# Will this change to a Trainium2 kernel pass its check?

The kernel runs 3 model parts in a row (sdxl, openelm, qwen317) on the 8 cores of one Trainium2 chip. It is written with Tile and Bass and kept as a source tree under src/, which a build step joins into one file. The check builds it, runs it in the instruction-level simulator with the race detector on, and compares the outputs with a reference. The source before the change passes.

## The change

~~~diff
--- a/src/sdxl/cross.py
+++ b/src/sdxl/cross.py
@@ -14,7 +14,7 @@
     for i in range(BLOCKS):
         inst = pe.eng.transpose(view[:, i, :], t["ckH"][:, 128 * i:128 * i + 128], t["ident"][:, :])
     n = pe.did(inst)
-    warm(s, 3, "rows")
+    warm(s, 6, "rows")
     return lambda: act.take(pe, n, t["ckT"][:], view)
 class Groups:
     def __init__(self, s):
@@ -71,45 +71,40 @@
         return lane, lane.take(s.pe, s.pe.did(inst), t["cmT"][:, cols, :], mp[:, 0:n, :])
 def attend(s):
     t, pe, act, dve, g = s.k.t, s.pe, s.act, s.dve, Groups(s)
-    q = g.queries(0, act), g.queries(1, dve)
+    own, theirs = t.pair_of("cross", "next"), t.pair_of("cross", "theirs")
+    q = [g.queries(0, act), g.queries(1, dve)]
+    s.ready(pe, pe.n, t["h2Sa"], t["h2Sb"])
     g.scores(0, q[0])
     g.softmax(0)
     g.scores(1, q[1])
     g.softmax(1)
-    sums, theirs = t.pair_of("cross", "next"), t.pair_of("cross", "theirs")
-    warm(s, 3, "cross")
-    q = [g.queries(2, dve)]
-    normed = [g.normalize(0)]
-    q.append(g.queries(3, dve))
+    q += g.queries(2, dve), g.queries(3, dve)
     s.ready(pe, pe.n, t["s_wcq"])
-    g.scores(2, q[0])
-    put = [g.turn(0, normed[0], act)]
-    g.scores(3, q[1])
-    normed.append(g.normalize(1))
-    g.softmax(2)
-    g.softmax(3)
-    put.append(g.turn(1, normed[1], dve))
-    w = lambda i: t["s_wco"][:, i % BLOCKS, :]
-    mix = lambda i: t["cmT"][:, i, :]
-    mixed = g.mix(0, put[0], dve), g.mix(1, put[1], dve)
-    normed += g.normalize(2), g.normalize(3)
-    for each, part, last in zip(mixed, (range(0, 3), range(3, 5)), (False, True)):
-        pe.wait(*each)
-        project(s, sums, mix, w, part, first=False, last=False)
-        if not last:
-            put.append(g.turn(2, normed[2], act))
-            put.append(g.turn(3, normed[3], dve))
+    for i in (2, 3):
+        g.scores(i, q[i])
+        g.softmax(i)
+    warm(s, 2, "cross")
+    normed = {i: g.normalize(i) for i in (0, 2, 3)}
+    put = {2: g.turn(2, normed[2], act), 3: g.turn(3, normed[3], dve)}
+    normed[1] = g.normalize(1)
     mixed = g.mix(2, put[2], act), g.mix(3, put[3], dve)
+    put |= {0: g.turn(0, normed[0], act), 1: g.turn(1, normed[1], dve)}
+    mix, w = (lambda i: t["cmT"][:, i, :]), (lambda i: t["s_wco"][:, i % BLOCKS, :])
     for each in mixed:
         pe.wait(*each)
     counts = project(s, theirs, mix, w, range(BLOCKS, 2 * BLOCKS))
     for b, lane in enumerate((act, dve)):
         out = t[f"coS{b}"]
         s.ready(lane, lane.take(pe, counts[b], out[:], theirs[:, b, 0:320]), out)
+    for i in range(2):
+        pe.wait(*mixed[i])
+    for each in [g.mix(0, put[0], act), g.mix(1, put[1], dve)]:
+        pe.wait(*each)
+    project(s, own, mix, w, range(BLOCKS), first=False, last=False)
 def run(k):
     with section(k, "cross") as s:
         attend(s)
-        s.finished(s.pe, "h2Sa", "h2Sb", "h2Ra", "h2Rb", "ckT", "cqT", "cP", "cPT", "cmT", "cvH", "s_wco", "ident", *k.pair)
+        s.finished(s.pe, "h2Ra", "h2Rb", "ckT", "cqT", "cP", "cPT", "cmT", "cvH", "s_wco", "ident", *k.pair)
         s.seal(s.act, s.dve)
         s.finished(s.act, "stc", "cP", "cPT", "cmT", "cqT", "epsc", *k.pair)
         s.finished(s.dve, "stc", "cP", "cPT", "cmT", "cqT", *k.pair)
--- a/src/sdxl/plan.py
+++ b/src/sdxl/plan.py
@@ -7,7 +7,7 @@
     "rows": [("sums", (0, 1), ()), ("spread", (2, 3, 4, 5), ()), ("vectors", (7,), ()), ("small", (2,), ("spread",)),
              ("turned", (3, 2), ("spread", "small")), ("keys_turned", (7,), ("vectors",)), ("next", (4, 5), ("spread",)), ("spare", (6,), ())],
     "cross": [("next", (4, 5), ()), ("queries", (6, 7, 6, 7), ()), ("spare", (3,), ()), ("scores", (0, 1, 2, 3), ("spare",)),
-              ("turned", (0, 1, 2, 3), ("scores",)), ("mixed", (6, 7, 6, 7), ("queries",)), ("theirs", (0, 1), ("turned",))],
+              ("turned", (0, 1, 2, 3), ("scores",)), ("mixed", (6, 7, 6, 7), ("queries",)), ("theirs", (2, 3), ("turned",))],
     "ffn": [("spare", (7,), ()), ("ring", tuple(range(8)), ("spare",))],
     "sum": [("sums", (6, 7), ()), ("spare", (4,), ())],
 }
--- a/src/sdxl/rows.py
+++ b/src/sdxl/rows.py
@@ -46,7 +46,7 @@
         n = add_partial(s, sums)
         def ahead():
             add_partial(s, again, last=False)
-            warm(s, 1, "rows")
+            warm(s, 3, "rows")
         norm(s, sums, n, 0, t["c_xn"], (t["h2Sa"], t["h2Sb"]), ahead=ahead, beside=lambda: cross.turn_keys(s, copied))
         s.finished(s.pe, "opR0", "opR1", "sumF", "xr", "turnX", "rows6", "lanes2", "ident", "pair2", "ckH", "c_xn", "stl", "vstage1", *k.pair)
         s.seal(s.act, s.dve)
~~~

## Review

The diff reorders attend in src/sdxl/cross.py, moves the PSUM pair named theirs to banks 2 and 3, and ends h2Sa and h2Sb early through s.ready. Which waits do queries, scores, softmax, normalize, turn and mix each take and hand on in lines 1 to 80 of the file before the change?

~~~text
$ cat -n src/sdxl/cross.py | sed -n '1,80p'
1	from src.common.arena import BF16
2	from src.common.exchange import to_sibling
3	from src.common.fold import project
4	from src.common.order import section
5	from src.common.softmax import divide, exponentials, minus_max
6	from src.common.warm import warm
7	from src.sdxl.config import BLOCKS, ROWS_SENT, SCALE
8	GROUPS = ((0, 0, 3), (0, 3, 2), (1, 0, 3), (1, 3, 2))
9	TILES = [kk for piece in (ROWS_SENT[0] + ROWS_SENT[1], ROWS_SENT[2]) for kk in piece]
10	def turn_keys(s, free):
11	    t, pe, act = s.k.t, s.pe, s.act
12	    pe.wait(s.dve, free)
13	    view = t.bank("rows", "keys_turned").bitcast(BF16).rearrange("p (k n) -> p k n", k=8)[:, 0:BLOCKS, :]
14	    for i in range(BLOCKS):
15	        inst = pe.eng.transpose(view[:, i, :], t["ckH"][:, 128 * i:128 * i + 128], t["ident"][:, :])
16	    n = pe.did(inst)
17	    warm(s, 3, "rows")
18	    return lambda: act.take(pe, n, t["ckT"][:], view)
19	class Groups:
20	    def __init__(self, s):
21	        self.s, st = s, s.k.t["stc"]
22	        self.nmax, self.tot, self.inv = st[:, 0:10], st[:, 10:20], st[:, 20:30]
23	        self.scored, self.exps = {}, {}
24	    def blocks(self, g):
25	        side, first, n = GROUPS[g]
26	        return slice(BLOCKS * side + first, BLOCKS * side + first + n)
27	    def rows(self, side, kk):
28	        c, j = kk // 5, kk % 5
29	        return self.s.k.t[("h2S", "h2R")[side] + "ab"[j // 3]][:, c, j % 3, :]
30	    def queries(self, g, lane):
31	        s, t, (side, first, n) = self.s, self.s.k.t, GROUPS[g]
32	        ps = t.bank("cross", "queries", g).rearrange("p (b n) -> p b n", b=8)
33	        for b in range(n):
34	            for kk in TILES:
35	                col = 128 * (first + b)
36	                inst = s.pe.eng.matmul(ps[:, b, :], t["s_wcq"][:, kk, col:col + 128], self.rows(side, kk), start=kk == TILES[0], stop=kk == TILES[-1])
37	        return lane, lane.take(s.pe, s.pe.did(inst), t["cqT"][:, self.blocks(g), :], ps[:, 0:n, :], SCALE)
38	    def scores(self, g, ready):
39	        s, t, (_, first, n) = self.s, self.s.k.t, GROUPS[g]
40	        s.pe.wait(*ready)
41	        ps, at = t.bank("cross", "scores", g).rearrange("p (b n) -> p b n", b=4), self.blocks(g).start
42	        for b in range(n):
43	            for p in range(2):
44	                rows = slice(64 * p, 64 * p + 64)
45	                inst = s.pe.eng.matmul(ps[rows, b, :], t["cqT"][rows, at + b, :], t["ckT"][rows, first + b, :], start=True, stop=True)
46	        self.scored[g] = ps, s.pe.did(inst)
47	    def softmax(self, g):
48	        t, (_, _, n), cols = self.s.k.t, GROUPS[g], self.blocks(g)
49	        ps, m = self.scored[g]
50	        m = minus_max(self.s, m, ps[:, 0:n, :], self.nmax[:, cols])
51	        self.exps[g] = exponentials(self.s, m, [ps[:, b, :] for b in range(n)], [t["cP"][:, b, :] for b in range(cols.start, cols.stop)],
52	                                    self.nmax[:, cols], self.tot[:, cols])
53	    def normalize(self, g):
54	        t, cols = self.s.k.t, self.blocks(g)
55	        return self.s.dve, divide(self.s, self.exps[g], [t["cP"][:, b, :] for b in range(cols.start, cols.stop)], self.tot[:, cols], self.inv[:, cols])
56	    def turn(self, g, ready, lane):
57	        s, t, n, cols = self.s, self.s.k.t, GROUPS[g][2], self.blocks(g)
58	        s.pe.wait(*ready)
59	        pt = t.bank("cross", "turned", g).bitcast(BF16).rearrange("p (b n) -> p b n", b=8)
60	        for b in range(n):
61	            inst = s.pe.eng.transpose(pt[:, b, :], t["cP"][:, cols.start + b, :], t["ident"][:, :])
62	        return lane, lane.take(s.pe, s.pe.did(inst), t["cPT"][:, cols, :], pt[:, 0:n, :])
63	    def mix(self, g, ready, lane):
64	        s, t, (_, first, n), cols = self.s, self.s.k.t, GROUPS[g], self.blocks(g)
65	        s.pe.wait(*ready)
66	        mp = t.bank("cross", "mixed", g).rearrange("p (b n) -> p b n", b=8)
67	        for b in range(n):
68	            for p in range(2):
69	                col = 128 * (first + b) + 64 * p
70	                inst = s.pe.eng.matmul(mp[64 * p:64 * p + 64, b, :], t["cvH"][:, col:col + 64], t["cPT"][:, cols.start + b, 64 * p:64 * p + 64], start=True, stop=True)
71	        return lane, lane.take(s.pe, s.pe.did(inst), t["cmT"][:, cols, :], mp[:, 0:n, :])
72	def attend(s):
73	    t, pe, act, dve, g = s.k.t, s.pe, s.act, s.dve, Groups(s)
74	    q = g.queries(0, act), g.queries(1, dve)
75	    g.scores(0, q[0])
76	    g.softmax(0)
77	    g.scores(1, q[1])
78	    g.softmax(1)
79	    sums, theirs = t.pair_of("cross", "next"), t.pair_of("cross", "theirs")
80	    warm(s, 3, "cross")
~~~

In cross.py:38-71 scores, turn and mix wait on the passed lane count, and turn 2 and 3 share banks with the new theirs. The diff also moves warm on the cross spare bank 3 behind scores(3), whose bank is also 3. Hazards named: warm against softmax(3) in bank 3, theirs in banks 2 and 3, early end of h2Sa and h2Sb. Which columns does warm write, and with what wait?

~~~text
$ cat -n src/common/warm.py | sed -n '1,30p'
1	def warm(s, n, stage, use="spare", cut=1):
2	    ident, width = s.k.t["ident"], 4 // cut
3	    moving = ident[:, :].unsqueeze(1).broadcast_to([128, width, 128])
4	    bank = s.k.t.bank(stage, use)[:, 0:128 * width]
5	    for _ in range(n * cut):
6	        s.pe.eng.matmul(bank, ident[:, :], moving, start=True, stop=True)
~~~

warm.py:2-6 takes columns 0 to 511 of the bank (width 4 times 128 at the default cut of 1), starts afresh and contains no wait. cross.py:49-52 sends the scores bank to minus_max and exponentials. Which engines read that bank there, and does the code make the tensor engine wait for either of them?

~~~text
$ cat -n src/common/softmax.py | sed -n '1,40p'
1	from src.common.kernel import Act, Alu, AX
2	def minus_max(s, n, ps, out):
3	    s.dve.wait(s.pe, n)
4	    return s.dve.did(s.dve.eng.tensor_reduce(out=out, in_=ps, axis=AX.X, op=Alu.max, negate=True))
5	def exponentials(s, n, ps, P, nmax, tot):
6	    s.act.wait(s.dve, n)
7	    for b, (src, out) in enumerate(zip(ps, P)):
8	        n = s.act.did(s.act.eng.activation(out, src, Act.Exp, bias=nmax[:, b:b + 1], accum_out=tot[:, b:b + 1]))
9	    return n
10	def divide(s, n, P, tot, inv):
11	    dve = s.dve
12	    dve.wait(s.act, n)
13	    dve.wait(dve, dve.did(dve.eng.reciprocal(inv, tot)))
14	    for b, out in enumerate(P):
15	        n = dve.did(dve.eng.tensor_scalar(out=out, in0=out, scalar1=inv[:, b:b + 1], scalar2=None, op0=Alu.mult))
16	    return n
~~~

cross.py obtains PSUM through t.bank and t.pair_of, of which the diff itself uses pair_of, while warm.py:4 goes through t.bank as well. Where are bank and pair_of defined, and where are the stages' bank lists turned into tiles that might order a second use of bank 3?

~~~text
$ grep -rnE 'def (bank|pair_of|ready|finished|wait|take|did|seal)\b|psum|PSUM|BANKS' src
src/sdxl/cross_kv.py:25:    def take(self):
src/sdxl/plan.py:2:BANKS = {
src/qwen317/plan.py:2:BANKS = {
src/schedule.py:12:    for table in (s_plan.BANKS, e_plan.BANKS, q_plan.BANKS):
src/common/arena.py:10:        self.pair = [nc.alloc_psum_tensor(f"pair{i}", [128, 2, 512], F32) for i in range(4)]
src/common/arena.py:21:    def bank(self, stage, use, i=0):
src/common/arena.py:23:    def pair_of(self, stage, use, i=0):
src/common/banks.py:5:    def take(self):
src/common/order.py:9:    def did(self, inst):
src/common/order.py:13:    def wait(self, lane, n=None):
src/common/order.py:24:    def take(self, pe, n, out, src, scale=None):
src/common/order.py:33:    def ready(self, lane, n, *tensors):
src/common/order.py:35:    def finished(self, lane, *tensors):
src/common/order.py:48:    def seal(self, *lanes):
src/openelm/plan.py:2:BANKS = {
~~~

softmax.py:3-8 shows dve reducing the scores bank and act reading it through exp, each after a wait on a producer; no pe wait stands there. The grep places the waits in src/common/order.py. Do take, ready or finished add a wait on pe, and what does ready do to h2Sa and h2Sb in the diff's early call?

~~~text
$ cat -n src/common/order.py | sed -n '1,75p'
1	from contextlib import contextmanager
2	from concourse import mybir
3	class Lane:
4	    def __init__(self, name, eng, sem):
5	        self.name, self.eng, self.sem = name, eng, sem
6	        self.start()
7	    def start(self):
8	        self.n, self.seen = 0, {}
9	    def did(self, inst):
10	        inst.then_inc(self.sem, 1)
11	        self.n += 1
12	        return self.n
13	    def wait(self, lane, n=None):
14	        n = lane.n if n is None else n
15	        if self.seen.get(lane.name, 0) < n:
16	            self.eng.wait_ge(lane.sem, n)
17	            self.seen[lane.name] = n
18	    def copy(self, out, src, scale=None):
19	        if self.name == "act":
20	            return self.did(self.eng.copy(out, src) if scale is None else self.eng.activation(out, src, mybir.ActivationFunctionType.Copy, scale=scale))
21	        if scale is None:
22	            return self.did(self.eng.tensor_copy(out, src))
23	        return self.did(self.eng.tensor_scalar(out=out, in0=src, scalar1=scale, scalar2=None, op0=mybir.AluOpType.mult))
24	    def take(self, pe, n, out, src, scale=None):
25	        self.wait(pe, n)
26	        return self.copy(out, src, scale)
27	class Section:
28	    def __init__(self, k, done):
29	        self.k, self.done, self.last, self.sealed = k, done, [], []
30	        self.pe, self.act, self.dve, self.pool = (k.lanes[n] for n in ("pe", "act", "dve", "pool"))
31	        for lane in k.lanes.values():
32	            lane.start()
33	    def ready(self, lane, n, *tensors):
34	        self.done.setdefault((lane.sem, n), []).extend(t[:] for t in tensors)
35	    def finished(self, lane, *tensors):
36	        self.last.append((lane, [self.k.t[t] if isinstance(t, str) else t for t in tensors]))
37	    def early(self, lane, *parts):
38	        for part in parts:
39	            if lane.name == "act":
40	                lane.did(lane.eng.copy(part, self.k.t["epsc"][0:part.shape[0], 0:1]))
41	            else:
42	                lane.did(lane.eng.memset(part, 0.0))
43	        lane.wait(lane)
44	    def touch(self, bank, *tensors):
45	        for t in tensors:
46	            col = self.k.t[t][:, 0, 0:1]
47	            self.pe.eng.matmul(bank[0:1, 0:1], col, col, start=True, stop=True)
48	    def seal(self, *lanes):
49	        self.sealed += lanes
50	    def close(self):
51	        for lane in self.sealed:
52	            mark = self.k.t["seal_" + lane.name]
53	            lane.did(lane.eng.copy(mark[:], self.k.t["epsc"][0:1, 0:1]) if lane.name == "act" else lane.eng.memset(mark[:], 0.0))
54	            self.finished(lane, mark)
55	        for lane, tensors in self.last:
56	            self.ready(lane, lane.n, *tensors)
57	@contextmanager
58	def section(k, name):
59	    done = {}
60	    with k.tc.tile_critical(name=name, done=done):
61	        s = Section(k, done)
62	        yield s
63	        s.close()
~~~

The same grep places bank and pair_of in src/common/arena.py lines 21 and 23 and the PSUM allocation in line 10. Are these fixed tensors without Tile slots?

~~~text
$ cat -n src/common/arena.py | sed -n '1,60p'
1	from concourse import mybir
2	F32, BF16 = mybir.dt.float32, mybir.dt.bfloat16
3	SLAB = 212480
4	SIZE = {F32: 4, BF16: 2}
5	class Arena:
6	    def __init__(self, nc, steps):
7	        self.nc, self.steps, self.regions, self.at, self.uses = nc, steps, [], {}, {}
8	        slab = nc.alloc_sbuf_tensor("arena", [128, SLAB // 4], F32)
9	        self.base = nc.lookup_mloc(slab).addr
10	        self.pair = [nc.alloc_psum_tensor(f"pair{i}", [128, 2, 512], F32) for i in range(4)]
11	    def plan_banks(self, table):
12	        for stage, uses in table.items():
13	            holder = {}
14	            for use, banks, leaving in uses:
15	                for q in banks:
16	                    assert holder.get(q, use) in (use, *leaving), f"{stage}: {use} takes bank {q} of {holder[q]}"
17	                    holder[q] = use
18	            self.uses[stage] = {use: banks for use, banks, _ in uses}
19	    def banks(self, stage, use):
20	        return [self.pair[q // 2][:, q % 2, :] for q in self.uses[stage][use]]
21	    def bank(self, stage, use, i=0):
22	        return self.banks(stage, use)[i]
23	    def pair_of(self, stage, use, i=0):
24	        a, b = self.uses[stage][use][2 * i:2 * i + 2]
25	        assert a % 2 == 0 and b == a + 1
26	        return self.pair[a // 2]
27	    def place(self, name, offset, shape, dtype, first, last):
28	        size = SIZE[dtype]
29	        for n in shape[1:]:
30	            size *= n
31	        a, b = self.steps.index(first), self.steps.index(last)
32	        assert a <= b and name not in self.at, f"{name}: {first} comes after {last}, or a name used twice"
33	        assert offset % 32 == 0 and offset + size <= SLAB, f"{name}: [{offset}, {offset + size}) does not fit"
34	        for other, lo, hi, c, d in self.regions:
35	            clash = offset < hi and lo < offset + size and a <= d and c <= b
36	            assert not clash, f"{name} and {other} share bytes while both are live"
37	        self.regions.append((name, offset, offset + size, a, b))
38	        self.at[name] = self.nc.alloc_sbuf_tensor_at(name, list(shape), dtype, offset=self.base + offset)
39	    def place_all(self, table):
40	        for row in table:
41	            self.place(*row)
42	    def __getitem__(self, name):
43	        return self.at[name]
~~~

order.py:9-43 adds waits through wait, take and early alone, and ready merely records tensors at a count; arena.py:10-26 returns fixed PSUM views. No line read orders warm behind softmax(3). A second hazard is that the own product now comes last on pe with last=False. Does project count that product, and where is it defined?

~~~text
$ grep -rnE . src/common/fold.py
1:from src.common.arena import BF16
2:from src.common.kernel import Act, Alu
3:from src.common.warm import warm
4:def halves(ap):
5:    return ap.rearrange("p (a n) -> p a n", a=2)
6:def start_from(s, pair, resid, ident, bias):
7:    for b in range(2):
8:        s.pe.eng.matmul(pair[:, b, 0:320], ident[:, :], resid[:, 320 * b:320 * b + 320], start=True, stop=False)
9:    add_row(s, pair, bias)
10:def add_row(s, pair, row, alone=False):
11:    for b in range(2):
12:        inst = s.pe.eng.matmul(pair[:, b, 0:320], s.k.t["lanes2"][:, :], row[:, 320 * b:320 * b + 320], start=alone, stop=alone)
13:    return s.pe.did(inst)
14:def project(s, pair, lhs, w, steps, first=True, last=True):
15:    pe, counts = s.pe, []
16:    for b in range(2):
17:        for i in steps:
18:            for c in range(2):
19:                col = 640 * c + 320 * b
20:                inst = pe.eng.matmul(pair[64 * c:64 * c + 64, b, 0:320], lhs(i), w(i)[:, col:col + 320],
21:                                     start=first and i == steps[0], stop=last and i == steps[-1])
22:        if last:
23:            counts.append(pe.did(inst))
24:    return counts
25:PIECES = ((0, 3), (3, 5))
26:def layer_norm(s, pair, n, gain, bias, xg, xn, st, small, stage, eps, ahead=None, beside=None):
27:    k, pe, act, dve = s.k, s.pe, s.act, s.dve
28:    bn, mom, tot = st[:, 0:12].rearrange("p (a b) -> p a b", b=6), st[:, 12:14], st[:, 14:18]
29:    ahead() if ahead else warm(s, 5, stage)
30:    for b in range(2):
31:        dve.wait(pe, n[b])
32:        m = dve.did(dve.eng.bn_stats(out=bn[:, b, :], in_=pair[:, b, 0:320]))
33:    dve.wait(dve, m)
34:    dve.wait(dve, dve.did(dve.eng.bn_aggr(out=mom, in_=bn)))
35:    m = dve.did(dve.eng.scalar_tensor_tensor(out=mom[:, 1:2], in0=mom[:, 0:1], scalar=mom[:, 0:1], in1=mom[:, 1:2], op0=Alu.mult, op1=Alu.add))
36:    pe.wait(dve, m)
37:    m = pe.did(pe.eng.matmul(small[:, 0:2], k.t["pair2"][:, :], mom, start=True, stop=True))
38:    put = beside() if beside else warm(s, 6, stage)
39:    dve.wait(pe, m)
40:    dve.wait(dve, dve.did(dve.eng.tensor_copy(tot[:, 0:2], small[:, 0:2])))
(60 lines in all)
~~~

The unwaited warm in bank 3 found in cross.py and warm.py would appear as a write by pe against reads by dve and act. Where does the library describe how the simulator's race detector treats PSUM accesses by different engines, by ordering or by overlap in time?

~~~text
$ grep -rnE '[Rr]ace.?[Dd]etect|data race|happens.before' docs
(library or docs, not printed)
~~~

fold.py:20-24 increments for project only if last is true, so the diff's closing own product gains no count there. The docs grep pointed to memories/02-psum.md lines 189 and 206: unordered use of one bank and quadrant by two engines is reported whatever the bytes. What did the old tail of attend run last on pe, and does anything count after it?

~~~text
$ cat -n src/sdxl/cross.py | sed -n '79,120p'
79	    sums, theirs = t.pair_of("cross", "next"), t.pair_of("cross", "theirs")
80	    warm(s, 3, "cross")
81	    q = [g.queries(2, dve)]
82	    normed = [g.normalize(0)]
83	    q.append(g.queries(3, dve))
84	    s.ready(pe, pe.n, t["s_wcq"])
85	    g.scores(2, q[0])
86	    put = [g.turn(0, normed[0], act)]
87	    g.scores(3, q[1])
88	    normed.append(g.normalize(1))
89	    g.softmax(2)
90	    g.softmax(3)
91	    put.append(g.turn(1, normed[1], dve))
92	    w = lambda i: t["s_wco"][:, i % BLOCKS, :]
93	    mix = lambda i: t["cmT"][:, i, :]
94	    mixed = g.mix(0, put[0], dve), g.mix(1, put[1], dve)
95	    normed += g.normalize(2), g.normalize(3)
96	    for each, part, last in zip(mixed, (range(0, 3), range(3, 5)), (False, True)):
97	        pe.wait(*each)
98	        project(s, sums, mix, w, part, first=False, last=False)
99	        if not last:
100	            put.append(g.turn(2, normed[2], act))
101	            put.append(g.turn(3, normed[3], dve))
102	    mixed = g.mix(2, put[2], act), g.mix(3, put[3], dve)
103	    for each in mixed:
104	        pe.wait(*each)
105	    counts = project(s, theirs, mix, w, range(BLOCKS, 2 * BLOCKS))
106	    for b, lane in enumerate((act, dve)):
107	        out = t[f"coS{b}"]
108	        s.ready(lane, lane.take(pe, counts[b], out[:], theirs[:, b, 0:320]), out)
109	def run(k):
110	    with section(k, "cross") as s:
111	        attend(s)
112	        s.finished(s.pe, "h2Sa", "h2Sb", "h2Ra", "h2Rb", "ckT", "cqT", "cP", "cPT", "cmT", "cvH", "s_wco", "ident", *k.pair)
113	        s.seal(s.act, s.dve)
114	        s.finished(s.act, "stc", "cP", "cPT", "cmT", "cqT", "epsc", *k.pair)
115	        s.finished(s.dve, "stc", "cP", "cPT", "cmT", "cqT", *k.pair)
116	def exchange_rows(k):
117	    to_sibling(k, [(k.t["h2R" + x], k.t["h2S" + x]) for x in "ab"])
118	def exchange_sums(k):
119	    to_sibling(k, [(k.t[f"coR{b}"], k.t[f"coS{b}"]) for b in range(2)])
~~~

The uncounted own product leaves the fate of its inputs open. Which stage steps do cmT and s_wco have, and which other source lines name h2Sa and h2Sb after the early release?

~~~text
$ grep -rnE 'h2S|"cmT"|s_wco' src
src/sdxl/cross.py:29:        return self.s.k.t[("h2S", "h2R")[side] + "ab"[j // 3]][:, c, j % 3, :]
src/sdxl/cross.py:71:        return lane, lane.take(s.pe, s.pe.did(inst), t["cmT"][:, cols, :], mp[:, 0:n, :])
src/sdxl/cross.py:92:    w = lambda i: t["s_wco"][:, i % BLOCKS, :]
src/sdxl/cross.py:93:    mix = lambda i: t["cmT"][:, i, :]
src/sdxl/cross.py:112:        s.finished(s.pe, "h2Sa", "h2Sb", "h2Ra", "h2Rb", "ckT", "cqT", "cP", "cPT", "cmT", "cvH", "s_wco", "ident", *k.pair)
src/sdxl/cross.py:114:        s.finished(s.act, "stc", "cP", "cPT", "cmT", "cqT", "epsc", *k.pair)
src/sdxl/cross.py:115:        s.finished(s.dve, "stc", "cP", "cPT", "cmT", "cqT", *k.pair)
src/sdxl/cross.py:117:    to_sibling(k, [(k.t["h2R" + x], k.t["h2S" + x]) for x in "ab"])
src/sdxl/rows.py:50:        norm(s, sums, n, 0, t["c_xn"], (t["h2Sa"], t["h2Sb"]), ahead=ahead, beside=lambda: cross.turn_keys(s, copied))
src/sdxl/plan.py:23:    ("s_wco", 72960, [128, 5, 1280], BF16, "setup", "s_rows"),
src/sdxl/plan.py:65:    ("cmT", 187392, [128, 10, 64], BF16, "s_rows", "s_rows"),
src/schedule.py:40:        stream.go("gate1", "up0", sent=["h2Sa", "h2Sb"])
~~~

cross.py:102-115 shows that theirs closed pe's work with a count, while the diff puts the uncounted own product last; plan.py:23 and 65 end s_wco and cmT at s_rows. schedule.py:40 sends gate1 against h2Sa and h2Sb. Which loads and sections follow cross there?

~~~text
$ cat -n src/schedule.py | sed -n '8,62p'
8	         "q_in", "q_ag", "q_ffn", "q_rs", "q_sum", "end"]
9	def plan(k):
10	    for table in (consts.REGIONS, s_plan.REGIONS, e_plan.REGIONS, q_plan.REGIONS):
11	        k.t.place_all(table)
12	    for table in (s_plan.BANKS, e_plan.BANKS, q_plan.BANKS):
13	        k.t.plan_banks(table)
14	    return Stream(k, s_loads.loads(k) | e_loads.loads(k) | q_loads.loads(k))
15	def q(what, a, b):
16	    return [f"q_{what}{i}" for i in range(a, b)]
17	def run(k):
18	    stream = plan(k)
19	    with k.tc.manual_schedule():
20	        setup.load_first(k)
21	        stream.go("x", "qkv")
22	        with section(k, "constants") as s:
23	            consts.make(s)
24	        stream.go("ckv", "wo")
25	        setup.load_rows(k)
26	        stream.go("wcq", "wco")
27	        qkv.run(k)
28	        qkv.exchange(k)
29	        with attn.exchange(k) as send_next:
30	            setup.load(k)
31	            attn.run(k)
32	            send_next()
33	            with section(k, "sums") as s:
34	                consts.make_sums(s)
35	        stream.go("gate0", sent=["opS0", "opS1a", "opS1b", "ckvS"])
36	        cross_kv.halves(k)
37	        rows.first(k)
38	        cross.exchange_rows(k)
39	        cross.run(k)
40	        stream.go("gate1", "up0", sent=["h2Sa", "h2Sb"])
41	        cross.exchange_sums(k)
42	        rows.last(k)
43	        ffn.gather(k)
44	        setup.burst(k, "small_tables", k.pool, tables.small_loads(k))
45	        stream.go("up1", "down0", "down1", "e_qkv", "e_wo0", "e_wo1", "e_wo2", sent=["h3Sab"])
46	        ffn.run(k)
47	        ffn.exchange(k)
48	        hand_over.finish(k)
49	        stream.go("e_gate", "e_up", *q("gate", 0, 2), sent=["rsS0", "rsS1", "rsS2", "rsS3a", "rsS3b"])
50	        with e_qkv.exchange(k):
51	            hand_over.run(k)
52	        stream.go("e_down", *q("gate", 2, 4), sent=["e_kvS"])
53	        hand_over.send_out(k)
54	        e_attn.run(k)
55	        e_ffn.gather(k)
56	        stream.go(*q("gate", 4, 8), *q("up", 0, 5), sent=["e_hS"])
57	        hand_over.store_out(k)
58	        with e_ffn.exchange(k):
59	            e_ffn.run(k)
60	        stream.go(*q("up", 5, 8), *q("down", 0, 1), sent=["e_rsS0", "e_rsS1a", "e_rsS1b"])
61	        q_intake.run(k)
62	        q_ffn.gather(k)
~~~

The same grep shows that s_wco begins at 72960 and cmT at 187392 in src/sdxl/plan.py. Which tensors of later steps take those bytes, so that a writer could be released by a pe count that leaves out the own product, and where do the h2S halves lie?

~~~text
$ cat -n src/sdxl/plan.py | sed -n '14,80p'
14	REGIONS = [
15	    ("s_wq", 0, [128, 10, 320], BF16, "setup", "s_self"),
16	    ("s_wk", 6400, [128, 10, 320], BF16, "setup", "s_self"),
17	    ("s_wv", 12800, [128, 10, 320], BF16, "setup", "s_self"),
18	    ("s_wckv", 19200, [128, 2, 16, 160], BF16, "setup", "s_self"),
19	    ("s_wo", 29440, [128, 3, 1280], BF16, "setup", "s_self"),
20	    ("opS0", 47360, [128, 1280], BF16, "s_self", "s_mix"),
21	    *((f"opS1{c}", 49920 + 1280 * i, [128, 640], BF16, "s_self", "s_mix") for i, c in enumerate("ab")),
22	    ("s_wcq", 60160, [128, 10, 640], BF16, "setup", "s_rows"),
23	    ("s_wco", 72960, [128, 5, 1280], BF16, "setup", "s_rows"),
24	    ("s_wg", 0, [128, 10, 640], BF16, "s_mix", "s_ffn"),
25	    ("s_wu", 12800, [128, 10, 640], BF16, "s_mix", "s_ffn"),
26	    ("s_wdn", 111360, [128, 5, 1280], BF16, "s_mix", "s_ffn"),
27	    ("stl", 132352, [128, 20], F32, "s_rows", "s_rows"),
28	    ("resid", 133376, [128, 640], F32, "s_oproj", "end"),
29	    ("rows6", 166912, [2, 6, 640], BF16, "setup", "s_rows"),
30	    ("row_down", 135936, [2, 640], BF16, "setup", "e_in"),
31	    ("norm4", 161792, [128, 4, 640], BF16, "s_rows", "s_rows"),
32	    ("xg", 199680, [128, 640], F32, "s_rows", "s_rows"),
33	    *((f"opR{m}", 37120 + 2560 * m, [128, 1280], BF16, "s_self", "s_oproj") for m in range(2)),
34	    ("ckR", 141312, [128, 8, 160], BF16, "s_self", "s_rows"),
35	    ("cvR", 143872, [128, 8, 160], BF16, "s_self", "s_rows"),
36	    ("h3Ra", 146432, [128, 8, 192], BF16, "s_ag", "s_ffn"),
37	    ("h3Rb", 149504, [128, 8, 192], BF16, "s_ag", "s_ffn"),
38	    ("h3Rc", 152576, [128, 8, 256], BF16, "s_ag", "s_ffn"),
39	    ("rsRa", 156672, [128, 3840], BF16, "s_rs", "e_in"),
40	    ("rsRb", 164352, [128, 1280], BF16, "s_rs", "e_in"),
41	    ("y0R", 166912, [128, 8, 640], BF16, "s_ffn", "end"),
42	    *((f"x{j}", 156672 + 2560 * j, [128, 1280], BF16, "setup", "s_self") for j in range(2)),
43	    *((f"xn{j}", 161792 + 2560 * j, [128, 1280], BF16, "s_self", "s_self") for j in range(2)),
44	    ("st1", 132608, [128, 64], F32, "s_self", "s_self"),
45	    ("st2", 132864, [128, 30], F32, "s_self", "s_self"),
46	    ("hT", 177152, [128, 10, 256], BF16, "s_self", "s_self"),
47	    *((name, a, [128, 2, 256], BF16, "s_self", "s_self") for name, a in (("qT", 187392), ("kTo", 188928), ("kTr", 190464))),
48	    *((name, a, [64, 256], BF16, "s_self", "s_self") for name, a in (("qT2", 188416), ("kTo2", 189952), ("kTr2", 191488))),
49	    ("vo", 192000, [128, 2, 320], BF16, "s_self", "s_self"),
50	    ("vr", 193280, [128, 2, 320], BF16, "s_self", "s_self"),
51	    ("P", 194560, [128, 4, 512], BF16, "s_self", "s_self"),
52	    ("PT", 198656, [128, 3, 4, 256], BF16, "s_self", "s_self"),
53	    ("mixS", 52480, [128, 3, 256], BF16, "setup", "s_self"),
54	    ("xr", 204800, [128, 640], BF16, "setup", "s_oproj"),
55	    ("mem", 111360, [128, 2048], BF16, "setup", "s_self"),
56	    ("memT", 115456, [128, 16, 128], BF16, "s_self", "s_self"),
57	    ("ckvS", 146432, [128, 320], BF16, "s_self", "s_mix"),
58	    ("ckT", 179712, [128, 5, 128], BF16, "s_rows", "s_rows"),
59	    ("c_xn", 182272, [128, 640], BF16, "s_rows", "s_rows"),
60	    *((f"{n}H", 90880 + 1280 * i, [128, 640], BF16, "s_oproj", "s_rows") for i, n in enumerate(("ck", "cv"))),
61	    *((f"h2{x}a", 85760 + 1280 * i, [128, 2, 3, 64], BF16, "s_rows", "s_rows") for i, x in enumerate("SR")),
62	    *((f"h2{x}b", 86528 + 1280 * i, [128, 2, 2, 64], BF16, "s_rows", "s_rows") for i, x in enumerate("SR")),
63	    *((f"co{x}{b}", 88320 + 640 * (2 * i + b), [128, 320], BF16, "s_rows", "s_rows") for i, x in enumerate("SR") for b in range(2)),
64	    ("cqT", 186112, [128, 10, 64], BF16, "s_rows", "s_rows"),
65	    ("cmT", 187392, [128, 10, 64], BF16, "s_rows", "s_rows"),
66	    ("cP", 194560, [128, 10, 128], BF16, "s_rows", "s_rows"),
67	    ("cPT", 197120, [128, 10, 128], BF16, "s_rows", "s_rows"),
68	    ("stc", 132864, [128, 32], F32, "s_rows", "s_rows"),
69	    ("f_xn", 177152, [128, 640], BF16, "s_rows", "s_rows"),
70	    ("h3Sab", 139776, [128, 2, 3, 64], BF16, "s_rows", "s_ag"),
71	    ("h3Sc", 140544, [128, 2, 2, 64], BF16, "s_rows", "s_ag"),
72	    ("hid", 187392, [128, 5, 512], BF16, "s_ffn", "s_ffn"),
73	    ("gel", 192512, [128, 2, 512], BF16, "s_ffn", "s_ffn"),
74	    *((f"rsS{m}", 194560 + 2560 * m, [128, 1280], BF16, "s_ffn", "s_rs") for m in range(3)),
75	    *((f"rsS3{c}", 202240 + 1280 * i, [128, 640], BF16, "s_ffn", "s_rs") for i, c in enumerate("ab")),
76	    ("y0", 204800, [128, 640], BF16, "e_in", "end"),
77	]
~~~

schedule.py:39-42 shows gate1 and up0 after cross and then exchange_sums and rows.last; plan.py:22-23 and 61-65 places h2S at 85760 and 86528, s_wco at 72960, cmT at 187392, and plan.py:72 places hid again at 187392. Does the check report warm in bank 3 against the reads by dve and act in softmax(3)?

## Verdict

1. The diff moves the cross call of warm, lowered from 3 to 2, from before scores(2) and scores(3) to directly after softmax(3), moves theirs to banks 2 and 3, puts the own product last and releases h2Sa and h2Sb early.
2. Bank 3 fires. plan.py gives bank 3 to spare and to scores(3). warm.py:4-6 overwrites columns 0-511 with no wait. scores(3) holds two blocks of 128 columns there. softmax.py:3-8 has dve reduce them and act exponentiate them. cross.py:38-52 leaves pe without a wait between scores(3) and warm; turn(2), which waits for dve, comes after it. The old warm stood before scores(3). arena.py:10-26 gives fixed views and order.py:13-17 adds just the explicit waits. plan_banks checks its table, not the call order.
3. theirs closes: turn(2) and turn(3) are copied by act and dve, mix(2) and mix(3) wait for those counts (cross.py:62-65), and theirs follows.
4. Mixed banks 6 and 7 close: the diff waits for mixed[i] before mix(0) and mix(1).
5. h2S closes for pe: queries(0) and queries(1) are its side-0 readers (cross.py:8, 29), counted at cross.py:37.
6. The own product uses last=False, and fold.py:22-23 gives it no count, so the close in order.py:55-56 omits its reads of cmT and s_wco. Whether a later writer meets them stays open; likely secondary.
7. Deadlock: the new pe, act and dve order shows no cycle. Step 2 weighs most: a data race.

Forecast: data race.

## The check

~~~text
tile_stack_sdxl_openelm_qwen317.py: 41 modules, 1823 lines
E   concourse.bass_interp.WorkerRaceCondition: Worker process crashed during simulation: 1 (exit code 1), 2 (exit code 1), 3 (exit code 1), 4 (exit code 1), 5 (exit code 1), 6 (exit code 1), 7 (exit code 1), 8 (exit code 1)
E   Worker 1 raised bass_rust.PsumBankConflict: PSUM bank conflict (core 0): DVE READ(pair1) and the earlier PE WRITE(pair1) both use PSUM bank 3, partitions 0-31, and nothing orders them: the earlier instruction is PE instruction #514 and engine DVE is only synchronized with PE instructions through #512. Two engines may not access one 2048-byte PSUM bank within the same 32-partition quadrant at the same time, reads included and whether or not their bytes overlap (here partitions 0-127 on PE and 0-127 on DVE): the bank is one single-ported RAM per partition and the hardware does not arbitrate. On trn2 the NEFF runs to completion and NRT reports TRAINIUM_NC_ERROR_TYPE_PSUM_COLLISION (NRT_EXEC_COMPLETED_WITH_ERR, code 1004), a colliding read can return corrupted data and a colliding Activation or DVE write is mostly dropped; measured for every pairing of a PE write, an Activation read or write and a DVE read or write in one block, clean across quadrants and across banks. Order the two with a semaphore wait, or put them on different banks. (neuron-cc's scheduler fences such pairs, in a 
E   Prior Instruction I-4579 :  PE Matmult out=[dt.float32@pair1_set+512:[[1024, 128], [1, 512]]] in=[dt.bfloat16@timed_kernel/ident_94_set:[[128, 128], [0, 4], [1, 128]], dt.bfloat16@timed_kernel/ident_94_set:[[128, 128], [1, 128]]] start_tensor_calc=True stop_tensor_calc=True tile_size=(128, 128) tile_position=(0, 0)  layer=timed_kernel
E   Current Instruction I-4574 : DVE TensorReduce wait:S[lane_pe]>=71 out=[dt.float32@timed_kernel/stc_178_set+8:[[32, 128], [1, 2]]] in=[dt.float32@pair1_set+512:[[1024, 128], [128, 2], [1, 128]]] op=AluOpType.max axis=AxisListType.X negate=True  update:S[lane_dve]++1 layer=timed_kernel
E   Prior WRITE AP: PhysicalAccessPattern(ap=[[1024, 128], [1, 512]], offset=512, dtype=dt.float32, dynamic_ap_info=None, memref='pair1', memsetref='pair1_set', shape_register=None, bass_ap=None)
E   Current READ AP: PhysicalAccessPattern(ap=[[1024, 128], [128, 2], [1, 128]], offset=512, dtype=dt.float32, dynamic_ap_info=None, memref='pair1', memsetref='pair1_set', shape_register=None, bass_ap=None)
E   Prior Instruction Traceback:
E     File "test_sim_stack_sdxl_openelm_qwen317.py", line 1161, in test_tile_stack_sdxl_openelm_qwen317
E       _rtest()
E     File "test_sim_stack_sdxl_openelm_qwen317.py", line 867, in test_tile_stack_sdxl_openelm_qwen317
E       _ret = tile_stack_sdxl_openelm_qwen317_kernel(tc, ins, outs)
E     File "src/main.py:14, in tile_stack_sdxl_openelm_qwen317_kernel
E       schedule__run(common_kernel__Kernel(tc, ins, outs, schedule__STEPS))
E     File "src/schedule.py:39, in schedule__run
E       sdxl_cross__run(k)
E     File "src/sdxl/cross.py:106, in sdxl_cross__run
E       sdxl_cross__attend(s)
E     File "src/sdxl/cross.py:86, in sdxl_cross__attend
E       common_warm__warm(s, 2, "cross")
E     File "src/common/warm.py:6, in common_warm__warm
E       s.pe.eng.matmul(bank, ident[:, :], moving, start=True, stop=True)
E   Current Instruction Traceback:
E     File "test_sim_stack_sdxl_openelm_qwen317.py", line 1161, in test_tile_stack_sdxl_openelm_qwen317
E       _rtest()
E     File "test_sim_stack_sdxl_openelm_qwen317.py", line 867, in test_tile_stack_sdxl_openelm_qwen317
E       _ret = tile_stack_sdxl_openelm_qwen317_kernel(tc, ins, outs)
E     File "src/main.py:14, in tile_stack_sdxl_openelm_qwen317_kernel
E       schedule__run(common_kernel__Kernel(tc, ins, outs, schedule__STEPS))
E     File "src/schedule.py:39, in schedule__run
E       sdxl_cross__run(k)
E     File "src/sdxl/cross.py:106, in sdxl_cross__run
E       sdxl_cross__attend(s)
E     File "src/sdxl/cross.py:85, in sdxl_cross__attend
E       g.softmax(i)
E     File "src/sdxl/cross.py:50, in softmax
E       m = common_softmax__minus_max(self.s, m, ps[:, 0:n, :], self.nmax[:, cols])
E     File "src/common/softmax.py:4, in common_softmax__minus_max
E       return s.dve.did(s.dve.eng.tensor_reduce(out=out, in_=ps, axis=common_kernel__AX.X, op=common_kernel__Alu.max, negate=True))
E   (The other workers' errors are in this exception's `raised`, and on stderr.)
1 failed
~~~

## Finding the cause

The run confirms the bank 3 hazard: warm at the changed cross.py line 86 is pe instruction 514, while dve is ordered with pe just through 512. Banks 6 and 7 of the queries use look like a free home, since scores(2) and scores(3) wait for their copies. Which calls of warm and which spare uses exist in the tree?

~~~text
$ grep -rnE 'warm\(|"spare"|"cross", "' src
src/sdxl/cross.py:17:    warm(s, 6, "rows")
src/sdxl/cross.py:32:        ps = t.bank("cross", "queries", g).rearrange("p (b n) -> p b n", b=8)
src/sdxl/cross.py:41:        ps, at = t.bank("cross", "scores", g).rearrange("p (b n) -> p b n", b=4), self.blocks(g).start
src/sdxl/cross.py:59:        pt = t.bank("cross", "turned", g).bitcast(BF16).rearrange("p (b n) -> p b n", b=8)
src/sdxl/cross.py:66:        mp = t.bank("cross", "mixed", g).rearrange("p (b n) -> p b n", b=8)
src/sdxl/cross.py:74:    own, theirs = t.pair_of("cross", "next"), t.pair_of("cross", "theirs")
src/sdxl/cross.py:86:    warm(s, 2, "cross")
src/sdxl/attn.py:92:        warm(s, 8, "attn", cut=4)
src/sdxl/attn.py:97:                warm(s, 1 + u % 2, "attn")
src/sdxl/attn.py:107:        warm(s, 3, "attn", "idle", cut=2)
src/sdxl/attn.py:117:        warm(s, 4, "attn", "idle", cut=2)
src/sdxl/rows.py:18:            warm(s, 4, "rows", cut=2)
src/sdxl/rows.py:24:    warm(s, 2, "rows", cut=2)
src/sdxl/rows.py:49:            warm(s, 3, "rows")
src/sdxl/rows.py:59:        warm(s, 6, "rows")
src/sdxl/rows.py:64:        warm(s, 6, "rows")
src/sdxl/plan.py:3:    "ln1": [("turned", (0, 1, 2), ()), ("vectors", (7,), ()), ("spare", (6,), ())],
src/sdxl/plan.py:4:    "qkv": [("spare", (6,), ()), ("k", (4, 5), ()), ("v", (7, 0), ()), ("q", (1, 2), ()), ("last", (3,), ()), ("mem", (4, 5), ("k",))],
src/sdxl/plan.py:5:    "attn": [("scores", (0, 1), ()), ("turned", (2, 3), ()), ("mixed", (4, 4, 4), ()), ("spare", (7,), ()), ("product", (6,), ()),
src/sdxl/plan.py:6:             ("out0", (5, 7, 6), ("product", "spare")), ("out1", (0, 1, 3, 2), ("scores", "turned")), ("idle", (4,), ("mixed",))],
src/sdxl/plan.py:8:             ("turned", (3, 2), ("spread", "small")), ("keys_turned", (7,), ("vectors",)), ("next", (4, 5), ("spread",)), ("spare", (6,), ())],
src/sdxl/plan.py:9:    "cross": [("next", (4, 5), ()), ("queries", (6, 7, 6, 7), ()), ("spare", (3,), ()), ("scores", (0, 1, 2, 3), ("spare",)),
src/sdxl/plan.py:11:    "ffn": [("spare", (7,), ()), ("ring", tuple(range(8)), ("spare",))],
src/sdxl/plan.py:12:    "sum": [("sums", (6, 7), ()), ("spare", (4,), ())],
src/sdxl/ffn.py:49:        warm(s, 12, "ffn")
src/sdxl/ffn.py:75:    warm(s, 1, "sum")
src/sdxl/ffn.py:79:    warm(s, 1, "sum")
src/sdxl/qkv.py:12:        warm(s, 2, "qkv")
src/sdxl/ln1.py:42:    warm(s, 13, "ln1", cut=2)
src/qwen317/plan.py:3:    "q_intake": [("picked", (2,), ()), ("small", (3,), ()), ("turned", (4,), ()), ("spare", (5,), ())],
src/qwen317/plan.py:4:    "q_ffn": [("gated", (0, 1, 2, 3), ()), ("turned", (4, 5), ()), ("spare", (7,), ()), ("down", (6, 7, 0, 1), ("gated", "spare"))],
src/qwen317/plan.py:5:    "q_sum": [("sums", (2, 3), ()), ("spare", (4,), ())],
src/qwen317/ffn.py:46:    s.touch(t.bank("q_ffn", "spare"), "q_wdn0")
src/qwen317/ffn.py:71:        warm(s, 12, "q_ffn")
src/qwen317/ffn.py:72:        s.touch(t.bank("q_ffn", "spare"), "q_wg", "q_wu")
src/qwen317/ffn.py:90:        warm(s, 8, "q_sum")
src/common/quarter.py:12:    idle = (lambda n: warm(s, n, stage)) if stage else lambda n: None
src/common/warm.py:1:def warm(s, n, stage, use="spare", cut=1):
src/common/fold.py:29:    ahead() if ahead else warm(s, 5, stage)
src/common/fold.py:38:    put = beside() if beside else warm(s, 6, stage)
(51 lines in all)
~~~

The run leaves untested the uncounted own product, which reads s_wco at bytes 72960 to 85760 (12800 bytes from plan.py:23). Which tensors of src/openelm/plan.py are placed at offsets from 60000 to 85759, or with a computed offset, and from which step do they live?

~~~text
$ grep -rnE ', (6[0-9]|7[0-9]|8[0-5])[0-9]{3}( \+ [^,]+)?, \[|REGIONS|f"[a-z_]+\{' src/openelm/plan.py
10:REGIONS = [
14:    ("e_wg", 71680, [128, 12, 448], BF16, "s_ag", "e_ffn"),
15:    ("e_wu", 82432, [128, 12, 448], BF16, "s_rs", "e_ffn"),
27:    ("y1R", 61440, [128, 8, 384], BF16, "e_ffn", "end"),
~~~

The run also leaves open which loads overwrite s_wco and h2S, a question raised by the stream lines in schedule.py:40-45. Where are the Stream class that orders these loads and its sent argument?

~~~text
$ grep -rnE 'class Stream|def go|sent|last=False' src/common
src/common/stream.py:11:class Stream:
src/common/stream.py:26:    def go(self, *steps, sent=()):
src/common/stream.py:29:            for name in sent:
src/common/stream.py:32:            next(iter(done.values())).extend(k.t[name][:] for name in sent)
~~~

The warm list shows cross.py:86 as the call that names the cross stage; openelm/plan.py:14 puts e_wg over s_wco from 71680, loaded by schedule.py:49 after ffn. The stream grep pointed to stream.py:26-32. What does rows.last do on pe with the own product's pair and the counts after it?

~~~text
$ cat -n src/sdxl/rows.py | sed -n '1,75p'
1	from src.common.consts import turn_vectors
2	from src.common.fold import add_row, halves, layer_norm, start_from, turn
3	from src.common.order import section
4	from src.common.warm import warm
5	from src.sdxl import cross
6	from src.sdxl.config import EPS
7	def norm(s, sums, n, i, xn, pieces, **shadow):
8	    t = s.k.t
9	    n = layer_norm(s, sums, n, t["norm4"][:, 2 * i, :], t["norm4"][:, 2 * i + 1, :], t["xg"], xn, t["stl"], t.bank("rows", "small"), "rows", EPS, **shadow)
10	    n = turn(s, xn, [(s.dve, m) for m in n], [x[:].rearrange("p c j n -> p j c n") for x in pieces], t.banks("rows", "turned"))
11	    for lane, m, x in zip((s.act, s.dve), n, pieces):
12	        s.ready(lane, m, x)
13	def spread(s):
14	    t, put = s.k.t, []
15	    for i in range(4):
16	        pair, lane = t.pair_of("rows", "spread", i % 2), (s.dve, s.act)[i % 2]
17	        if i == 2:
18	            warm(s, 4, "rows", cut=2)
19	        if i > 1:
20	            s.pe.wait(*put[i - 2])
21	        n = add_row(s, pair, t["rows6"][:, 2 + i, :], alone=True)
22	        put.append((lane, lane.take(s.pe, n, halves(t["norm4"][:, i, :]), pair[:, :, 0:320])))
23	    copied = turn_vectors(s, 1, t.bank("rows", "vectors"))()
24	    warm(s, 2, "rows", cut=2)
25	    s.pe.wait(*put[2])
26	    s.pe.wait(*put[3])
27	    return copied
28	def add_partial(s, pair, last=True):
29	    t, counts = s.k.t, []
30	    for m in range(2):
31	        for b in range(2):
32	            for c in range(2):
33	                col = 640 * c + 320 * b
34	                inst = s.pe.eng.matmul(pair[64 * c:64 * c + 64, b, 0:320], t["sumF"][:, m].rearrange("p h e t -> p (h e t)"), t[f"opR{m}"][:, col:col + 320], start=False, stop=last and m == 1)
35	            if m:
36	                counts.append(s.pe.did(inst))
37	    return counts
38	def first(k):
39	    t = k.t
40	    with section(k, "rows") as s:
41	        sums, again = t.pair_of("rows", "sums"), t.pair_of("rows", "next")
42	        start_from(s, sums, t["xr"], t["turnX"], t["rows6"][:, 0, :])
43	        copied = spread(s)
44	        start_from(s, again, t["xr"], t["turnX"], t["rows6"][:, 0, :])
45	        add_row(s, again, t["rows6"][:, 1, :])
46	        n = add_partial(s, sums)
47	        def ahead():
48	            add_partial(s, again, last=False)
49	            warm(s, 3, "rows")
50	        norm(s, sums, n, 0, t["c_xn"], (t["h2Sa"], t["h2Sb"]), ahead=ahead, beside=lambda: cross.turn_keys(s, copied))
51	        s.finished(s.pe, "opR0", "opR1", "sumF", "xr", "turnX", "rows6", "lanes2", "ident", "pair2", "ckH", "c_xn", "stl", "vstage1", *k.pair)
52	        s.seal(s.act, s.dve)
53	        s.finished(s.act, "stl", "epsc", "norm4", "ckT", *k.pair)
54	        s.finished(s.dve, "norm4", "xg", "vecs1", "stl", "c_xn", *k.pair)
55	def last(k):
56	    t = k.t
57	    with section(k, "rows_end") as s:
58	        sums, counts = t.pair_of("rows", "next"), []
59	        warm(s, 6, "rows")
60	        for b in range(2):
61	            counts.append(s.pe.did(s.pe.eng.matmul(sums[:, b, 0:320], t["ident"][:, :], t[f"coR{b}"][:], start=False, stop=True)))
62	        norm(s, sums, counts, 1, t["f_xn"], (t["h3Sab"], t["h3Sc"]))
63	        s.dve.did(s.dve.eng.tensor_copy(halves(t["resid"][:]), sums[:, :, 0:320]))
64	        warm(s, 6, "rows")
65	        s.finished(s.pe, "coR0", "coR1", "ident", "pair2", "f_xn", "stl", *k.pair[1:])
66	        s.seal(s.act)
67	        s.finished(s.act, "stl", "epsc", k.pair[1])
68	        s.finished(s.dve, "resid", "norm4", "xg", "stl", "f_xn", *k.pair[1:3])
~~~

The early release of h2Sa and h2Sb is left to stream.py:26-32, with the race output silent on it. How does go attach the sent names?

~~~text
$ cat -n src/common/stream.py | sed -n '1,45p'
1	RING = 6
2	def tiles(w, p=128):
3	    return w.rearrange("(k p) n -> p k n", p=p)
4	def runs(w, groups, tiles):
5	    return w.rearrange("(g p j) n -> p g j n", g=groups, j=tiles)
6	def in_columns(tensor, part, source, n=2):
7	    width = source.shape[-1] // n
8	    return [(tensor, part[..., width * i:width * i + width], source[..., width * i:width * i + width]) for i in range(n)]
9	def by_row(tensor, part, source):
10	    return [(tensor, part[:, :, j], source[:, :, j]) for j in range(source.shape[2])]
11	class Stream:
12	    def __init__(self, k, loads):
13	        self.k, self.loads, self.i = k, loads, 0
14	        self.sems = [k.tc.alloc_semaphore(f"stream{i}") for i in range(RING)]
15	    def issue(self, done, steps):
16	        sp, counts = self.k.sp, [0] * RING
17	        for step in steps:
18	            for tensor, part, source in self.loads[step]:
19	                r = self.i % RING
20	                if counts[r]:
21	                    sp.wait_ge(self.sems[r], counts[r])
22	                sp.dma_start(out=part, in_=source).then_inc(self.sems[r], 16)
23	                counts[r] += 16
24	                done.setdefault((self.sems[r], counts[r]), []).append(tensor[:])
25	                self.i += 1
26	    def go(self, *steps, sent=()):
27	        k, done = self.k, {}
28	        with k.tc.tile_critical(name="stream_" + steps[0], done=done):
29	            for name in sent:
30	                k.sp.clobber_nop([k.sp.lower_ap(k.t[name][:])])
31	            self.issue(done, steps)
32	            next(iter(done.values())).extend(k.t[name][:] for name in sent)
~~~

The crash output shows that the build accepted the uncounted product at the end of pe. Where in the library's tile.py is the done argument of tile_critical described and checked?

~~~text
$ grep -rnE '\bdone\b' lib/concourse/tile.py
(library or docs, not printed)
~~~

rows.py:57-68 shows pe counting again behind the own product, stream.py:26-32 ties the sent names to the first load, and the tile.py grep gave only unrelated lines 633, 650 and 2281, so the close of a section stays open. The patch moves the cross spare bank to 6. Does the check pass with warm there?

The message names DVE TensorReduce I-4574, from softmax.py:4, reading bank 3 while PE matmul I-4579, from warm.py:6, writes it. The changed cross.py:86 calls warm(s, 2, "cross") after the loop that issues scores(3) and softmax(3). plan.py:9 puts the cross spare use in bank 3, which is also the last bank of scores. warm contains no wait, and pe waits for neither dve nor act between scores(3) and warm, so instruction #514 can overwrite the scores while dve is ordered with pe through #512. Before the change warm came ahead of scores(3). The moved warm call set the race off. Bank 6 is free at that point: scores(0) waits for act's copy of queries(0), scores(2) for dve's copy of queries(2), and mix(2) follows on pe.

~~~diff
--- a/src/sdxl/plan.py
+++ b/src/sdxl/plan.py
@@ -6,8 +6,8 @@
              ("out0", (5, 7, 6), ("product", "spare")), ("out1", (0, 1, 3, 2), ("scores", "turned")), ("idle", (4,), ("mixed",))],
     "rows": [("sums", (0, 1), ()), ("spread", (2, 3, 4, 5), ()), ("vectors", (7,), ()), ("small", (2,), ("spread",)),
              ("turned", (3, 2), ("spread", "small")), ("keys_turned", (7,), ("vectors",)), ("next", (4, 5), ("spread",)), ("spare", (6,), ())],
-    "cross": [("next", (4, 5), ()), ("queries", (6, 7, 6, 7), ()), ("spare", (3,), ()), ("scores", (0, 1, 2, 3), ("spare",)),
-              ("turned", (0, 1, 2, 3), ("scores",)), ("mixed", (6, 7, 6, 7), ("queries",)), ("theirs", (2, 3), ("turned",))],
+    "cross": [("next", (4, 5), ()), ("queries", (6, 7, 6, 7), ()), ("scores", (0, 1, 2, 3), ()), ("spare", (6,), ("queries",)),
+              ("turned", (0, 1, 2, 3), ("scores",)), ("mixed", (6, 7, 6, 7), ("queries", "spare")), ("theirs", (2, 3), ("turned",))],
     "ffn": [("spare", (7,), ()), ("ring", tuple(range(8)), ("spare",))],
     "sum": [("sums", (6, 7), ()), ("spare", (4,), ())],
 }
~~~

The bank 3 conflict should go away, because warm writes bank 6 after both copies of that bank were waited for and before mix(2) on the same engine. The check likely passes; the remaining risk is the uncounted own product at the end of pe, whose inputs could meet a later writer.

~~~text
tile_stack_sdxl_openelm_qwen317.py: 41 modules, 1823 lines
Relative error of output 0 in the simulator: 4.930e-03
Relative error of output 1 in the simulator: 6.267e-03
Relative error of output 2 in the simulator: 7.393e-03
1 passed
~~~

## Why

In src/sdxl/cross.py the change moved the cross call of warm from before scores(2) to behind softmax(3), while src/sdxl/plan.py gave bank 3 both to spare and to scores(3). warm in src/common/warm.py writes all 512 columns without a wait, and pe waited for neither dve nor act between scores(3) and that call. The failing run reported PsumBankConflict on pair1, bank 3: pe's instruction #514 from warm against dve's tensor_reduce from softmax.py:4, with dve synchronized with pe only through #512. Moving the spare use to bank 6, with the rest of the change kept, passed. In these versions warm failed in bank 3 behind scores(3), whose softmax reads pe had not waited for, and held in bank 3 ahead of scores(3) or in bank 6 after pe had waited for the queries copies.

Read before the verdict: src/sdxl/cross.py:1-80, src/common/warm.py:1-30, src/common/softmax.py:1-40, src/common/order.py:1-75, src/common/arena.py:1-60, src/sdxl/cross.py:79-120, src/schedule.py:8-62, src/sdxl/plan.py:14-80.
